# Will this change to a Trainium2 kernel pass its check?

The kernel runs 3 model parts in a row (switch, bloom560, glmedge) on the 8 cores of one Trainium2 chip. It is written with Tile and Bass and kept as a source tree under src/, which a build step joins into one file. The check builds it, runs it in the instruction-level simulator with the race detector on, and compares the outputs with a reference. The source before the change passes.

## The change

~~~diff
--- a/src/glmedge/sections.py
+++ b/src/glmedge/sections.py
@@ -1,12 +1,12 @@
 from src.bloom560 import mlp as bloom_mlp
 from src.bloom560.config import FT
 from src.common.order import finished, section
-from src.common.warm import touch
+from src.common.warm import touch, warm
 from src.glmedge import mlp
 def feed(k):
     with section(
         k, "glm_mlp",
-        pe="ps w3g w3u x4n x4 hid3 wd3 ident",
+        pe="ps w3g w3u x4n x4 hid3 wd3 ident zeros",
         act="ps gate3 x4 zeros",
         dve="ps gate3 hid3",
     ):
@@ -19,14 +19,16 @@
         bloom_mlp.round_own(k, 1, bloom_mlp.add_partial(k, 1))
         finished(k, k.pe, "hid2", "pr_1", "wd2_2", "wd2_3")
         mlp.down(k, mlp.gate_up(k, turned))
+        warm(k, 6, 2)
 def finish(k):
-    with section(k, "glm_sum", pe="ps same16 parts3_0 parts3_1 parts3_2 parts3_3 parts3_4 pick3 y1b_0 y1b_1", act="ps zeros", dve="ps"):
+    with section(k, "glm_sum", pe="ps same16 parts3_0 parts3_1 parts3_2 parts3_3 parts3_4 pick3 y1b_0 y1b_1 zeros", act="ps zeros", dve="ps"):
         touch(k, spare=6)
         for n in range(2):
             mlp.residual(k, n)
             mlp.add_up(k, n)
         for n in range(2, 5):
             mlp.residual(k, n)
+        warm(k, 5, 2)
         for n in range(2, 5):
             mlp.add_up(k, n)
 
~~~

## Review

The diff adds warm(k, 6, 2) at the end of feed and warm(k, 5, 2) in finish, and lists zeros under pe in both sections. The question here is what warm does: which engine it runs on, which tile it reads and which PSUM tile it writes.

~~~text
$ cat -n src/common/warm.py | sed -n '1,60p'
1	from src.common.kernel import ACTF
2	def warm(k, bank, n):
3	    out = k.a.bank(bank) if isinstance(bank, int) else bank
4	    for _ in range(n):
5	        k.nc.tensor.matmul(out, k.a.zeros[:, 0:128], k.a.zeros[:], start=True, stop=True)
6	def touch(k, pe="", act="", dve="", bank=7, spare=6):
7	    nc, column = k.nc, k.a.first_column
8	    for name in pe.split():
9	        nc.tensor.matmul(k.a.bank(bank)[0:1, 0:1], column(name), k.a.zeros[:, 0:1], start=True, stop=True)
10	    for names, eng, c, row in ((act, nc.scalar, k.act, 0), (dve, nc.vector, k.dve, 32)):
11	        cells = [column(name) for name in names.split()] + ([] if spare is None else [k.a.bank(spare)[row : row + 1, 0:1]])
12	        for cell in cells:
13	            rows = slice(0, 128) if cell.shape[0] == 128 else slice(row, row + 1)
14	            last = eng.activation(cell, k.a.zeros[rows, 0:1], ACTF.Copy) if eng is nc.scalar else eng.memset(cell, 0.0)
15	        c.wait(eng, c(last))
16	    return k.dve.n
~~~

warm issues n PE matmuls that read k.a.zeros and write the whole of k.a.bank(bank) with start and stop set; no wait or count is issued with them. The question here is which PSUM banks the GLM mlp functions write and read, on which engine, and with which waits.

~~~text
$ cat -n src/glmedge/mlp.py | sed -n '1,80p'
1	from src.common.arena import BF
2	from src.common.columns import eight
3	from src.common.kernel import ACTF, ALU
4	from src.common.order import finished
5	from src.glmedge.config import FT, KT, PIECES
6	BANKS = (2, 7, 3, 4, 5)
7	class Fold:
8	    def __init__(self, k, w):
9	        self.k, self.w, self.ticks = k, w, {}
10	    def multiply(self, tiles=range(KT), on_dve=False):
11	        k, s, v, w = self.k, self.k.nc.scalar, self.k.nc.vector, self.w
12	        for t in tiles:
13	            x, g = w[:, 0, t, :], eight(k.a, "glmedge_g_m", t)
14	            self.ticks[t] = (k.dve, k.dve(v.tensor_scalar_mul(x, x, g))) if on_dve else (k.act, k.act(s.activation(x, x, ACTF.Copy, scale=g)))
15	    def add(self, tiles=range(KT), done=0):
16	        k, v, w = self.k, self.k.nc.vector, self.w
17	        for t in tiles:
18	            if t >= done:
19	                counter, tick = self.ticks[t]
20	                counter.wait(v, tick)
21	            last = v.scalar_tensor_tensor(w[:, 0, t, :], w[:, 1, t, :], eight(k.a, "glmedge_g_m", t, 1), w[:, 0, t, :], op0=ALU.mult, op1=ALU.add)
22	        k.dve(last)
23	def turn(k):
24	    nc, a, act = k.nc, k.a, k.act
25	    ticks = []
26	    for half, bank in enumerate((5, 6)):
27	        out = a.bank(bank, dtype=BF)[:, 0:512]
28	        for t in range(4):
29	            last = nc.tensor.transpose(out[:, 128 * t : 128 * t + 128], a.x4n[:, 4 * half + t :: KT], a.ident[:])
30	        k.pe.wait(nc.scalar, k.pe(last))
31	        ticks.append(act(nc.scalar.copy(a.x4[:, 4 * half : 4 * half + 4, :], out.rearrange("p (k r) -> p k r", k=4))))
32	    return ticks
33	def gate_up(k, turned):
34	    nc, a, pe, v, s, dve, act = k.nc, k.a, k.pe, k.nc.vector, k.nc.scalar, k.dve, k.act
35	    hid = a.hid3[:].rearrange("p m t -> p (m t)")
36	    ticks = []
37	    for i, w in enumerate((a.w3g, a.w3u)):
38	        for first, n in ((0, 4), (4, 2)):
39	            for m in range(first, first + n):
40	                out = a.bank(3 + 2 * i + first // 4)[:, 128 * (m % 4) : 128 * (m % 4) + 128]
41	                for t in range(KT):
42	                    act.wait(nc.tensor, turned[i or t // 4])
43	                    last = nc.tensor.matmul(out, w[:, 0, t, m::FT], a.x4[:, t, :], start=t == 0, stop=t == KT - 1)
44	            tick = pe(last)
45	            pe.wait(v if i else s, tick)
46	            lo, hi = 128 * first, 128 * (first + n)
47	            if i == 0:
48	                gate = act(s.activation(a.gate3[:, lo:hi], a.bank(3 + first // 4)[:, 0 : hi - lo], ACTF.Silu))
49	            else:
50	                act.wait(v, gate)
51	                ticks.append(dve(v.tensor_tensor(hid[:, lo:hi], a.gate3[:, lo:hi], a.bank(5 + first // 4)[:, 0 : hi - lo], op=ALU.mult)))
52	    return ticks
53	def down(k, hid):
54	    nc, a, pe = k.nc, k.a, k.pe
55	    for n, cols in enumerate(PIECES):
56	        out = a.bank(BANKS[n])[:, 0 : cols.stop - cols.start]
57	        for m in range(FT):
58	            k.dve.wait(nc.tensor, hid[m // 4])
59	            last = nc.tensor.matmul(out, a.hid3[:, m, :], a.wd3[:, m, cols], start=m == 0, stop=m == FT - 1)
60	        eng, c, copy = (nc.scalar, k.act, nc.scalar.copy) if n % 2 else (nc.vector, k.dve, nc.vector.tensor_copy)
61	        pe.wait(eng, pe(last))
62	        c(copy(getattr(a, f"part3_{n}")[:], out), by=2)
63	        finished(k, c, f"part3_{n}", before=1)
64	def rows(n):
65	    return slice(32 * (n // 2), 32 * (n // 2) + 16)
66	def pieces(k):
67	    return [(getattr(k.a, f"y2_{n}")[rows(n), :], cols) for n, cols in enumerate(PIECES)]
68	def total(k, n):
69	    return k.a.bank(n % 2)[rows(n), 0 : PIECES[n].stop - PIECES[n].start]
70	def residual(k, n):
71	    cols, y1b = slice(PIECES[n].start % 1024, (PIECES[n].stop - 1) % 1024 + 1), (k.a.y1b_0, k.a.y1b_1)
72	    k.nc.tensor.matmul(total(k, n), k.a.pick3[0:32, :], y1b[cols.start // 512][0:32, cols.start % 512 : (cols.stop - 1) % 512 + 1], start=True, stop=False)
73	def add_up(k, n):
74	    nc, a = k.nc, k.a
75	    tick = k.pe(nc.tensor.matmul(total(k, n), a.same16[:], getattr(a, f"parts3_{n}")[:], start=False, stop=True))
76	    eng, c, copy = (nc.scalar, k.act, nc.scalar.copy) if n % 2 else (nc.vector, k.dve, nc.vector.tensor_copy)
77	    k.pe.wait(eng, tick)
78	    c(copy(getattr(a, f"y2_{n}")[rows(n), :], total(k, n)), by=2)
79	    finished(k, c, f"y2_{n}", before=1)
~~~

warm was seen to carry no wait of its own, so the order must come from elsewhere. The question here is what section and finished do with the names listed under each engine.

~~~text
$ cat -n src/common/order.py | sed -n '1,80p'
1	from contextlib import contextmanager
2	class Counter:
3	    def __init__(self, tc, name, engine):
4	        self.sem, self.engine, self.n = tc.alloc_semaphore(name), engine, 0
5	        self.seen = {}
6	    def __call__(self, ins, by=1):
7	        ins.then_inc(self.sem, by)
8	        self.n += by
9	        return self.n
10	    def wait(self, engine, tick):
11	        if tick > self.seen.get(engine, 0):
12	            engine.wait_ge(self.sem, tick)
13	            self.seen[engine] = tick
14	    def reset(self):
15	        self.n, self.seen = 0, {}
16	def finished(k, counter, *names, before=0):
17	    k.early.setdefault((counter.sem, counter.n - before), []).extend(getattr(k.a, x)[:] for x in names)
18	@contextmanager
19	def section(k, name, **uses):
20	    counters = dict(pe=k.pe, act=k.act, dve=k.dve, pool=k.pool)
21	    for c in counters.values():
22	        c.reset()
23	    k.stream.reset()
24	    k.early, done = {}, {}
25	    with k.tc.tile_critical(name=name, done=done):
26	        yield
27	        for which, names in uses.items():
28	            c = counters[which]
29	            assert c.n, (name, which)
30	            done.setdefault((c.sem, c.n), []).extend(getattr(k.a, x)[:] for x in names.split())
31	        for key, tensors in (*k.early.items(), *k.stream.done.items()):
32	            done.setdefault(key, []).extend(tensors)
~~~

order.py lines 27 to 30 tie the pe list to count c.n, and warm adds no count, so at the end of feed its two matmuls come after the last PE tick, taken in down (mlp.py line 61). Hazards: H1 the uncounted bank 6 write against touch(spare=6), H2 reads of zeros, H3 bank 5 readers, H4 zeros listed under pe closing a cycle. The question here is which places in src call glmedge feed and finish, and which sections exist with which lists.

~~~text
$ grep -rnE 'section\(|feed\(|finish\(|tile_critical|def exchange|pe="' src
src/bloom560/sections.py:13:    with section(
src/bloom560/sections.py:15:        pe="ps comb back_in ident z2 zeros vrows vquads wraw2 ba2 wext2 bx2",
src/bloom560/sections.py:19:        touch(k, pe="comb", act="z2t", dve="y0b z2")
src/bloom560/sections.py:31:    with section(
src/bloom560/sections.py:33:        pe="ps ident wqkv2 zall2_0 zall2_1 zall2_2 zall2_3 vt2 qa2 qb2 k2 p2 pt2 v2 nat2 zeros",
src/bloom560/sections.py:39:        touch(k, pe="wqkv2", act="qa2 vt2 v2 p2", dve="k2 qb2 s2 mix2")
src/bloom560/sections.py:51:    with section(
src/bloom560/sections.py:53:        pe="ps zeros ones brow2 ident y0b got2 wo2 z3 hid2 wu2_0 wu2_1 wu2_2 wu2_3 wd2_0 wd2_1",
src/bloom560/sections.py:57:        touch(k, pe="wo2 wu2_0 wu2_1 wu2_2 wu2_3 wd2_0 wd2_1", act="hid2", dve="z3 h3t x3r")
src/bloom560/sections.py:76:    with section(
src/bloom560/sections.py:78:        pe="ps h3p hid2 hr2 wu2_0 wu2_1 wu2_2 wu2_3 wd2_0 wd2_1 wd2_2 wd2_3",
src/bloom560/sections.py:99:    with section(
src/bloom560/sections.py:101:        pe="ps hid2 wd2_0 wd2_1 wd2_2 wd2_3",
src/bloom560/sections.py:114:def feed(k):
src/bloom560/sections.py:115:    with section(
src/bloom560/sections.py:117:        pe="ps ident hid2 pr_0 wd2_1 wd2_2",
src/switch/sections.py:12:    with section(
src/switch/sections.py:14:        pe="ps ident zeros six x1all h1t w_raw qa1 qb1 k1 p1 pt1 v1 nat1 flip",
src/switch/sections.py:89:    with section(
src/switch/sections.py:91:        pe="ps ident selg compact xo got1a got1b wo1 sel h1 zeros below mown owner mine ones split blocks nrowb six eight sloperow",
src/switch/sections.py:99:        touch(k, pe="wo1", act="sent", dve="h1", bank=6, spare=5)
src/switch/sections.py:116:    with section(
src/switch/sections.py:118:        pe="ps sent_in compact hc w_e_gate w_e_up hid1 w_e_down expand eo zeros",
src/switch/sections.py:123:        touch(k, pe="compact", act="hc relu1", dve="hid1", spare=5)
src/schedule.py:42:        bloom.feed(k)
src/schedule.py:48:            glm.feed(k)
src/schedule.py:53:            glm.finish(k)
src/common/warm.py:6:def touch(k, pe="", act="", dve="", bank=7, spare=6):
src/common/order.py:19:def section(k, name, **uses):
src/common/order.py:25:    with k.tc.tile_critical(name=name, done=done):
src/common/exchange.py:6:def exchange(k, parts, **pattern):
src/glmedge/sections.py:6:def feed(k):
src/glmedge/sections.py:7:    with section(
src/glmedge/sections.py:9:        pe="ps w3g w3u x4n x4 hid3 wd3 ident",
src/glmedge/sections.py:22:def finish(k):
src/glmedge/sections.py:23:    with section(k, "glm_sum", pe="ps same16 parts3_0 parts3_1 parts3_2 parts3_3 parts3_4 pick3 y1b_0 y1b_1", act="ps zeros", dve="ps"):
~~~

The grep placed glm.feed at schedule.py line 48 and glm.finish at line 53. The question here is what schedule.py places between those two lines and after line 53.

~~~text
$ cat -n src/schedule.py | sed -n '1,70p'
1	from concourse import mybir
2	from src.bloom560 import sections as bloom
3	from src.common.exchange import Blocks, Rows, exchange, on_rank0, relay
4	from src.glmedge import mlp as glm_mlp
5	from src.glmedge import sections as glm
6	from src.switch import sections as switch
7	from src.switch.fallback import fallback, read_flag
8	HEADS, ROWS = "R p S t -> S p R t", "R (S j) a f -> S (R j) a f"
9	def run(k):
10	    a = k.a
11	    y0, y1 = Rows(k, [a.y0b], k.outs[0]), Rows(k, [a.y1b_0, a.y1b_1], k.outs[1])
12	    y2 = Blocks(k, glm_mlp.pieces(k), a.y2all, k.outs[2])
13	    with k.tc.manual_schedule():
14	        switch.attend(k)
15	        exchange(k, [(a.got1a[0:64], a.mix1a[0:64]), (a.got1b[64:128], a.mix1b[64:128])], rearrange=HEADS)
16	        switch.dispatch(k)
17	        exchange(k, [(a.sent_in[:], a.sent[:])], rearrange=ROWS, sizes=dict(j=16))
18	        switch.expert(k)
19	        quarters = (a.zall2_0, a.zall2_1, a.zall2_2, a.zall2_3)
20	        with relay(k, [a.back_in[:], *(x[:] for x in quarters)], []) as to:
21	            to.send(a.back_in[:], a.back[:], rearrange=ROWS, sizes=dict(j=16))
22	            to.settle()
23	            fallback(k, read_flag(k))
24	            bloom.begin(k)
25	            for b, out in enumerate(quarters):
26	                to.send(out[:].rearrange("p r k t -> p r (k t)"), a.z2t[:, b, :, :].rearrange("p k t -> p (k t)"), repeat="R p f -> S p R f")
27	        bloom.attend(k)
28	        y0.own()
29	        exchange(k, [(a.got2[:], a.mix2[:])], rearrange=HEADS)
30	        bloom.project(k)
31	        outs = [a.h3p[:], a.prq3[0:32, :], a.pr_0[:], a.x4n[:], a.pr_1[:]]
32	        with relay(k, outs, [y0.moves()]) as to:
33	            to.swap([(a.h3p[:], a.h3t[:])])
34	            to.move(y0.moves())
35	            bloom.neighbour(k)
36	            to.swap([(a.prq3[0:32, :], a.pq3[32:64, :])])
37	            to.swap([(a.pr_0[:], a.pp_0[:])])
38	            bloom.rows(k)
39	            to.send(a.x4n[:], a.z4[1:32:2, :], repeat="R j f -> S (R j) f")
40	            to.settle()
41	            to.swap([(a.pr_1[:], a.pp_1[:])])
42	        bloom.feed(k)
43	        on_rank0(k, y0.store)
44	        parts = [(getattr(a, f"parts3_{n}")[:], getattr(a, f"part3_{n}")[:]) for n in range(len(glm_mlp.PIECES))]
45	        with relay(k, [out for out, _ in parts], [y1.moves(0), y1.moves(1), y2.moves()]) as to:
46	            to.move(y1.moves(0))
47	            on_rank0(k, lambda: y1.store(0))
48	            glm.feed(k)
49	            to.move(y1.moves(1))
50	            on_rank0(k, lambda: (y1.store(1), y1.own()))
51	            for part in parts:
52	                to.send(*part, rearrange="R (S j) f -> S (R j) f", sizes=dict(j=16))
53	            glm.finish(k)
54	            y2.own()
55	            to.move(y2.moves())
56	        on_rank0(k, y2.store, mybir.EngineType.Activation)
~~~

order.py line 25 hands done to tile_critical, and its meaning decides H1 and H4. The question here is which pages under docs describe tile_critical and its done map.

~~~text
$ grep -rnE 'tile_critical|done=|done map|critical' docs
(library or docs, not printed)
~~~

exchange traffic lies between glm.feed (schedule.py line 48) and glm.finish (line 53). The grep pointed to 02-tile.md lines 118 to 160 for critical sections. The question here is what done= orders for accesses after the last listed count.

~~~text
$ cat -n docs/trainium-docs/programming-models/02-tile.md | sed -n '114,180p'
(library or docs, not printed)
~~~

H2 and H4 depend on who writes zeros. The question here is every line of src/common that names zeros.

~~~text
$ grep -rnE zeros src/common
src/common/warm.py:5:        k.nc.tensor.matmul(out, k.a.zeros[:, 0:128], k.a.zeros[:], start=True, stop=True)
src/common/warm.py:9:        nc.tensor.matmul(k.a.bank(bank)[0:1, 0:1], column(name), k.a.zeros[:, 0:1], start=True, stop=True)
src/common/warm.py:14:            last = eng.activation(cell, k.a.zeros[rows, 0:1], ACTF.Copy) if eng is nc.scalar else eng.memset(cell, 0.0)
src/common/constants.py:14:    ("zeros", [512], BF),
src/common/constants.py:18:ALL = "side ident flip below blocks ones zeros count pos16 counti row16 same16 owner"
src/common/constants.py:24:    g.memset(a.zeros[:], 0.0)
~~~

By the docs page 02-tile.md, Tile makes code after a section with done= wait for the value listed for a tile if that code depends on how the section used the tile, and the kernel is to list true values. zeros has the one memset at constants.py line 24. The question here is whether exchange, relay, on_rank0 or Rows add an order of PE before glm.finish.

~~~text
$ cat -n src/common/exchange.py | sed -n '1,80p'
1	from contextlib import contextmanager
2	from concourse import mybir
3	from concourse.replica_groups import get_cc_xor_peer_info
4	from src.common.arena import BF
5	from src.common.kernel import CORES
6	def exchange(k, parts, **pattern):
7	    sent = k.nc.gpsimd.remote_dma_broadcast_local_sem_inc * len(parts)
8	    with k.tc.collective(replica_groups=CORES, shared_outs=[out for out, _ in parts], sems=len(parts) + 1) as cc:
9	        local, sems = cc.sems[0], cc.sems[1:]
10	        for (out, in_), sem in zip(parts, sems):
11	            inc = cc.remote_dma_broadcast_einops(out, in_, remote_sem=sem, local_sem=local, **pattern)
12	            cc.wait_inc(sem, inc, acquire=[out])
13	        cc.wait_inc(local, sent, acquire_for_writing=[in_ for _, in_ in parts], block_collective=True)
14	class Relay:
15	    def __init__(self, k, cc):
16	        self.k, self.cc, self.sems, self.leaving, self.moved = k, cc, list(cc.sems), [], []
17	        self.sent, self.gone = self.take(2)
18	    def take(self, n):
19	        taken, self.sems = self.sems[:n], self.sems[n:]
20	        return taken
21	    def swap(self, pairs):
22	        cc, sems = self.cc, self.take(len(pairs))
23	        for arm in self.k.tc.SwitchCoreId([mybir.EngineType.Pool], n=128):
24	            peer, back = (get_cc_xor_peer_info(x, 1, node_id_4=arm.node_id_4) for x in (arm.logical, arm.logical ^ 1))
25	            for (out, in_), sem in zip(pairs, sems):
26	                cc.remote_dma(out, in_, remote_sem=sem, pid=peer.peer_pid, routing_id=peer.peer_routing_id, dma_engine_mask=engines(peer, in_))
27	            for (out, in_), sem in zip(pairs, sems):
28	                cc.wait_inc(sem, engines(back, in_).bit_count(), acquire=[out])
29	    def send(self, out, in_, **pattern):
30	        (sem,) = self.take(1)
31	        self.cc.wait_inc(sem, self.cc.remote_dma_broadcast_einops(out, in_, remote_sem=sem, local_sem=self.sent, **pattern), acquire=[out])
32	        self.leaving.append(in_)
33	    def settle(self):
34	        if self.leaving:
35	            inc = self.k.nc.gpsimd.remote_dma_broadcast_local_sem_inc * len(self.leaving)
36	            self.cc.wait_inc(self.sent, inc, acquire_for_writing=self.leaving, block_collective=True)
37	        self.leaving = []
38	    def move(self, moves):
39	        n, cc = len(moves), self.cc
40	        sems = self.take(min(n, 2))
41	        for arm in self.k.tc.SwitchCoreId([mybir.EngineType.Pool], n=128):
42	            rank = arm.logical % 8
43	            info = lambda of, r: get_cc_xor_peer_info(of, r, node_id_4=arm.node_id_4)
44	            total = lambda i: sum(engines(info(arm.logical ^ r, r), moves[i][0], i, n).bit_count() for r in range(1, 8))
45	            for i, (part, _, place) in enumerate(moves if rank else ()):
46	                peer = info(arm.logical, rank)
47	                cc.remote_dma(place(rank), part, remote_sem=sems[-(i == n - 1)], local_sem=self.gone, pid=peer.peer_pid, routing_id=peer.peer_routing_id, dma_engine_mask=engines(peer, part, i, n))
48	            for sem, which in zip(sems, (range(n - 1), [n - 1])[-len(sems) :] if not rank else ()):
49	                cc.wait_inc(sem, sum(map(total, which)), acquire=[moves[i][1] for i in which])
50	        self.moved += [(part, i, n) for i, (part, _, _) in enumerate(moves)]
51	    def end(self):
52	        self.settle()
53	        for arm in self.k.tc.SwitchCoreId([mybir.EngineType.Pool], n=128) if self.moved else ():
54	            rank = arm.logical % 8
55	            if rank:
56	                peer = get_cc_xor_peer_info(arm.logical, rank, node_id_4=arm.node_id_4)
57	                left = sum(engines(peer, part, i, n).bit_count() for part, i, n in self.moved)
58	                self.cc.wait_inc(self.gone, left, acquire_for_writing=[part for part, _, _ in self.moved])
59	@contextmanager
60	def relay(k, outs, moves):
61	    sems = len(outs) + sum(min(len(call), 2) for call in moves) + 2
62	    outs = outs + [every for call in moves for _, every, _ in call]
63	    with k.tc.collective(replica_groups=CORES, shared_outs=outs, sems=sems, stream="swap") as cc:
64	        to = Relay(k, cc)
65	        yield to
66	        to.end()
67	def on_rank0(k, work, *engines):
68	    for arm in k.tc.SwitchCoreId([mybir.EngineType.SP, *engines], n=128):
69	        if arm.logical % 8 == 0:
70	            work()
71	def engines(peer, part, i=0, of=1):
72	    bits = [1 << b for b in range(16) if peer.peer_dma_mask >> b & 1]
73	    n = max(1, min(part.shape[0] // 4, len(bits)))
74	    if n < len(bits):
75	        n = min(n, len(bits) // min(of, 4))
76	    first = n * i % len(bits)
77	    return sum(bits[first : first + n])
78	class Rows:
79	    def __init__(self, k, tiles, out):
80	        rows, at, self.k, self.parts = out[:, :].rearrange("(b r j) f -> b r j f", b=4, r=8), 0, k, []
~~~

The tile ps is in the pe list of each section that the grep printed. The question here is how bank slices ps in arena.py.

~~~text
$ cat -n src/common/arena.py | sed -n '1,60p'
1	from concourse import mybir
2	BF, F32, I32 = mybir.dt.bfloat16, mybir.dt.float32, mybir.dt.int32
3	SIZE = {BF: 2, F32: 4, I32: 4}
4	BYTES = 210_944
5	W0 = 0
6	WU2, WO2, WQ2 = 65_536, 131_072, 147_456
7	A0 = 158_208
8	C0 = 206_848
9	def nbytes(free, dtype):
10	    n = SIZE[dtype]
11	    for x in free:
12	        n *= x
13	    return n
14	class Arena:
15	    def __init__(self, tc, *plans):
16	        nc = tc.nc
17	        nc.alloc_sbuf_tensor("arena", [128, BYTES], mybir.dt.uint8)
18	        base = nc.sbuf_base - BYTES
19	        self.plan = {}
20	        for plan in plans:
21	            for name, (offset, free, dtype) in plan.items():
22	                assert name not in self.plan and offset % 32 == 0 and offset + nbytes(free, dtype) <= BYTES, name
23	                self.plan[name] = (offset, free, dtype)
24	                setattr(self, name, nc.alloc_sbuf_tensor_at(name, [128, *free], dtype, offset=base + offset))
25	        self.ps = nc.alloc_psum_tensor("ps", [128, 4096], F32)
26	    def first_column(self, name):
27	        column = getattr(self, name)[:]
28	        while len(column.shape) > 2:
29	            column = column[:, 0]
30	        return column[:, 0:1]
31	    def bank(self, b, n=1, dtype=F32):
32	        view = self.ps[:, 512 * b : 512 * (b + n)]
33	        return view if dtype == F32 else view.bitcast(dtype)
34	def stack(base, *items, end=BYTES):
35	    plan, at = {}, base
36	    for name, free, dtype in items:
37	        plan[name] = (at, free, dtype)
38	        at += -(-nbytes(free, dtype) // 32) * 32
39	    assert at <= end, (items[-1][0], at, end)
40	    return plan
~~~

relay, send, move and swap (exchange.py lines 14 to 66) use the Pool queue and semaphores, on_rank0 uses SP and, at schedule.py line 56, also Activation. ps is one tensor of 4096 columns (arena.py line 25), and bank(6) is columns 3072 to 3584 of ps (arena.py line 32). The question here is what Rows.own and Blocks.own issue, since schedule.py line 50 calls y1.own before glm.finish.

~~~text
$ cat -n src/common/exchange.py | sed -n '78,125p'
78	class Rows:
79	    def __init__(self, k, tiles, out):
80	        rows, at, self.k, self.parts = out[:, :].rearrange("(b r j) f -> b r j f", b=4, r=8), 0, k, []
81	        for tile in tiles:
82	            n = tile.shape[1]
83	            self.parts.append((tile, k.nc.dram_tensor(f"{tile.name}_all", [4, 8, 32, n], BF), rows[:, :, :, at : at + n]))
84	            at += n
85	    def own(self):
86	        for tile, _, rows in self.parts:
87	            self.k.nc.sync.dma_start(out=rows[:, 0, :, :], in_=tile[:])
88	    def moves(self, i=0):
89	        tile, every, _ = self.parts[i]
90	        return [(tile[:], every[:, :, :, :], lambda rank: every[:, rank, :, :])]
91	    def store(self, i=0):
92	        _, every, rows = self.parts[i]
93	        pieces = lambda rows: rows.rearrange("r j f -> r (j f)").rearrange("r (c e) -> c r e", e=2048)
94	        sync = self.k.nc.sync
95	        if len(self.parts) > 1:
96	            out, in_ = (x.rearrange("b r j f -> (r j) b f") for x in (rows[:, 1:, :, :], every[:, 1:, :, :]))
97	            sync.dma_start(out=out, in_=in_)
98	            return
99	        for b in range(4):
100	            sync.dma_start(out=pieces(rows[b, 1:, :, :]), in_=pieces(every[b, 1:, :, :]))
101	class Blocks:
102	    def __init__(self, k, pieces, every, out):
103	        self.k, self.pieces, self.every, self.out = k, pieces, every, out
104	    def own(self):
105	        for piece, cols in self.pieces:
106	            self.k.nc.sync.dma_start(out=self.out[0:16, cols], in_=piece)
107	    def moves(self):
108	        place = lambda cols: lambda rank: self.every[16 * rank : 16 * rank + 16, cols]
109	        return [(piece, self.every[:, cols], place(cols)) for piece, cols in self.pieces]
110	    def store(self):
111	        last = self.pieces[-1][1]
112	        for queue, cols in ((self.k.nc.sync, slice(0, last.start)), (self.k.nc.scalar, last)):
113	            queue.dma_start(out=self.out[16:, cols], in_=self.every[16:, cols])
~~~

The read of src showed no drain so far. The question here is whether a barrier, drain or sem_clear stands anywhere in src.

~~~text
$ grep -rnE 'barrier|drain|sem_clear|dma_reset|manual_dep|issue_after' src
(nothing)
~~~

Rows.own and Blocks.own issue SP DMAs, and a grep over src finds no barrier, drain or sem_clear. The question for the check is whether it reports the bank 6 pair.

## Verdict

1. The change adds two PE matmuls on bank 6 behind mlp.down in feed, and two on bank 5 in finish. warm.py lines 3 to 5 give them no wait and no count.
2. Entry of the feed warm: down waits for hid[1] (mlp.py line 58), the DVE tick of the bank 6 read (line 51), so that read is ordered.
3. Exit of the feed warm: the last PE count is taken at mlp.py line 61, before it. order.py line 30 lists ps under that count. The old code ended PE work at that count.
4. In finish, touch(k, spare=6) makes ACT write row 0 and DVE row 32 of bank 6 (warm.py lines 10 to 14). Their waits for ps cover PE only up to that count. Between the sections, the lines read issue Pool transfers and SP DMAs; src holds no barrier or drain. Nothing read orders the two matmuls before these writes.
5. Bank 5 in finish: the last bank 5 reader is the DVE copy for n=4 (mlp.py lines 60 to 62), covered by the dve list. add_up counts PE afterwards and uses banks 0 and 1, so this is closed.
6. zeros: the grep of src/common shows one write, the memset at constants.py line 24, and no later writer was seen that would wait for the listed counts. No cycle was found.
7. Step 4 weighs most: PE against ACT and DVE in bank 6, likely reported as a data race.

Forecast: data race.

## The check

~~~text
tile_stack_switch_bloom560_glmedge.py: 40 modules, 1963 lines
E   concourse.bass_interp.WorkerRaceCondition: Worker process crashed during simulation: 1 (exit code 1), 2 (exit code 1), 3 (exit code 1), 4 (exit code 1), 5 (exit code 1), 6 (exit code 1), 7 (exit code 1), 8 (exit code 1)
E   Worker 1 raised bass_rust.PsumBankConflict: PSUM bank conflict (core 0): DVE WRITE(ps) and the earlier PE WRITE(ps) both use PSUM bank 6, partitions 32-63, and nothing orders them: the earlier instruction is PE instruction #1585 and engine DVE is only synchronized with PE instructions through #1583. Two engines may not access one 2048-byte PSUM bank within the same 32-partition quadrant at the same time, reads included and whether or not their bytes overlap (here partitions 0-127 on PE and 32-32 on DVE): the bank is one single-ported RAM per partition and the hardware does not arbitrate. On trn2 the NEFF runs to completion and NRT reports TRAINIUM_NC_ERROR_TYPE_PSUM_COLLISION (NRT_EXEC_COMPLETED_WITH_ERR, code 1004), a colliding read can return corrupted data and a colliding Activation or DVE write is mostly dropped; measured for every pairing of a PE write, an Activation read or write and a DVE read or write in one block, clean across quadrants and across banks. Order the two with a semaphore wait, or put them on different banks. (neuron-cc's scheduler fences such pairs, in a pa
E   Prior Instruction I-4827 :  PE Matmult out=[dt.float32@ps_set+3072:[[4096, 128], [1, 512]]] in=[dt.bfloat16@timed_kernel/zeros_104_set:[[512, 128], [1, 512]], dt.bfloat16@timed_kernel/zeros_104_set:[[512, 128], [1, 128]]] start_tensor_calc=True stop_tensor_calc=True tile_size=(128, 128) tile_position=(0, 0)  layer=timed_kernel
E   Current Instruction I-5032 : DVE Memset wait:S[DMAHOSTGEN2_88]>=24 out=[dt.float32@ps_set+134144:[[4096, 1], [1, 1]]] mode=Const constant=0  update:S[dve]++1 layer=timed_kernel
E   Prior WRITE AP: PhysicalAccessPattern(ap=[[4096, 128], [1, 512]], offset=3072, dtype=dt.float32, dynamic_ap_info=None, memref='ps', memsetref='ps_set', shape_register=None, bass_ap=None)
E   Current WRITE AP: PhysicalAccessPattern(ap=[[4096, 1], [1, 1]], offset=134144, dtype=dt.float32, dynamic_ap_info=None, memref='ps', memsetref='ps_set', shape_register=None, bass_ap=None)
E   Prior Instruction Traceback:
E     File "test_sim_stack_switch_bloom560_glmedge.py", line 1161, in test_tile_stack_switch_bloom560_glmedge
E       _rtest()
E     File "test_sim_stack_switch_bloom560_glmedge.py", line 867, in test_tile_stack_switch_bloom560_glmedge
E       _ret = tile_stack_switch_bloom560_glmedge_kernel(tc, ins, outs)
E     File "src/main.py:32, in tile_stack_switch_bloom560_glmedge_kernel
E       schedule__run(k)
E     File "src/schedule.py:48, in schedule__run
E       glmedge_sections__feed(k)
E     File "src/glmedge/sections.py:22, in glmedge_sections__feed
E       common_warm__warm(k, 6, 2)
E     File "src/common/warm.py:5, in common_warm__warm
E       k.nc.tensor.matmul(out, k.a.zeros[:, 0:128], k.a.zeros[:], start=True, stop=True)
E   Current Instruction Traceback:
E     File "test_sim_stack_switch_bloom560_glmedge.py", line 1161, in test_tile_stack_switch_bloom560_glmedge
E       _rtest()
E     File "test_sim_stack_switch_bloom560_glmedge.py", line 867, in test_tile_stack_switch_bloom560_glmedge
E       _ret = tile_stack_switch_bloom560_glmedge_kernel(tc, ins, outs)
E     File "src/main.py:32, in tile_stack_switch_bloom560_glmedge_kernel
E       schedule__run(k)
E     File "src/schedule.py:53, in schedule__run
E       glmedge_sections__finish(k)
E     File "src/glmedge/sections.py:25, in glmedge_sections__finish
E       common_warm__touch(k, spare=6)
E     File "src/common/warm.py:14, in common_warm__touch
E       last = eng.activation(cell, k.a.zeros[rows, 0:1], common_kernel__ACTF.Copy) if eng is nc.scalar else eng.memset(cell, 0.0)
E   (The other workers' errors are in this exception's `raised`, and on stderr.)
1 failed
~~~

## Finding the cause

The check's message answers the last question: it reports bank 6, the feed warm against the DVE memset of touch, with DVE synchronized with PE through #1583 and the warm at #1585. The question for this patch is whether touch on bank 4 in finish, clear of both warm banks, is ordered.

PsumBankConflict names PE #1585, the second matmul of warm(k, 6, 2) at src/glmedge/sections.py line 22, and the DVE memset of touch(k, spare=6) at line 25, both in bank 6, partitions 32 to 63. PE's last count in feed is taken at mlp.py line 61, and warm adds none. order.py line 30 lists ps under that count, so the DVE wait in glm_sum reaches PE only through #1583. The added line 22 set it off. Bank 4 is used in feed for n=3 of BANKS (mlp.py line 6): the matmuls are counted at line 61, and the ACT copy at line 62 is the last ACT count, listed for ps. In finish the totals use banks 0 and 1 and the new warm uses bank 5, so bank 4 serves as the spare.

~~~diff
--- a/src/glmedge/sections.py
+++ b/src/glmedge/sections.py
@@ -22,7 +22,7 @@
         warm(k, 6, 2)
 def finish(k):
     with section(k, "glm_sum", pe="ps same16 parts3_0 parts3_1 parts3_2 parts3_3 parts3_4 pick3 y1b_0 y1b_1 zeros", act="ps zeros", dve="ps"):
-        touch(k, spare=6)
+        touch(k, spare=4)
         for n in range(2):
             mlp.residual(k, n)
             mlp.add_up(k, n)
~~~

The kernel should pass. The ACT and DVE writes of touch fall in bank 4, whose PE writes and ACT copy in feed are covered by the listed counts. The feed warm keeps bank 6 and the finish warm bank 5, and no reader of either follows in glm_sum, so outputs should stay the same.

~~~text
tile_stack_switch_bloom560_glmedge.py: 40 modules, 1963 lines
Relative error of output 0 in the simulator: 4.141e-03
Relative error of output 1 in the simulator: 6.899e-03
Relative error of output 2 in the simulator: 7.873e-03
1 passed
~~~

## Why

In src/glmedge/sections.py the added warm(k, 6, 2) ends feed with two PE matmuls into bank 6 of ps. warm gives them no count, and the last PE count in feed, under which src/common/order.py lists ps, is taken before them in down of src/glmedge/mlp.py. In finish, touch(k, spare=6) writes bank 6 from ACT and DVE. The first run raised PsumBankConflict for the DVE memset against PE instruction #1585, with DVE synchronized with PE only through #1583. The run with touch(k, spare=4), both warm calls kept, passed. The runs do not isolate the ACT write.

What failed was a touch whose spare was the bank of uncounted warm matmuls closing the section before it; what held was the same touch with bank 4 as spare, or with no such warm before it.

Read before the verdict: src/common/warm.py:1-60, src/glmedge/mlp.py:1-80, src/common/order.py:1-80, src/schedule.py:1-70, docs/trainium-docs/programming-models/02-tile.md:114-180, src/common/exchange.py:1-80, src/common/arena.py:1-60, src/common/exchange.py:78-125.
